# Will this change to a Trainium2 kernel pass its check?

The kernel runs 3 model parts in a row (gptneo, yuan, nllbd) on the 8 cores of one Trainium2 chip. It is written with Tile and Bass and kept as a source tree under src/, which a build step joins into one file. The check builds it, runs it in the instruction-level simulator with the race detector on, and compares the outputs with a reference. The source before the change passes.

## The change

~~~diff
--- a/src/schedule.py
+++ b/src/schedule.py
@@ -61,7 +61,7 @@
     env.warm.spin(50)
     small = yuan("small")
     own, gath = own_gath = neo_hand.settle(env, neo, got, second, parts)
-    cached.turn(11)
+    cached.turn(9)
     rstd = yuan_project.scale(env, gath, small)
     raw_qk = yuan_project.queries_keys(env, gath, qkv)
     held = rope.tiles(yuan)
~~~

## Review

The diff changes one argument in src/schedule.py, cached.turn(11) to cached.turn(9), between neo_hand.settle and the later queries_keys and rope.tiles calls. This look reads the code around that line: what is cached, and which later calls touch it again?

~~~text
$ cat -n src/schedule.py | sed -n '30,100p'
30	        with tc.manual_schedule(engines=ALL):
31	            layers(env)
32	def layers(env):
33	    nc = env.nc
34	    neo, yuan, nllbd = (Placer(env.arena, name, plan) for name, plan in (("neo", NEO), ("yuan", YUAN), ("nllbd", NLLBD)))
35	    x = neo("x")
36	    env.stream.load(x, (x[:], env.ins["gptneo_x"][:, :]))
37	    first, second = Table(env, "first", 0, 5), Table(env, "second", 1024, 5)
38	    first.add("gptneo_g_m", "gptneo_b_m", "gptneo_b_up")
39	    second.add("gptneo_b_down", "yuan_g_a", "yuan_cos", "yuan_sin")
40	    for block in COLUMNS:
41	        second.add(f"nllbd_g_{block}", f"nllbd_b_{block}", *(f"nllbd_{b}" for b in BIASES[block]))
42	    second.add("nllbd_b_ck", "nllbd_b_cv", "nllbd_b_o", "nllbd_b_co", "nllbd_b_down")
43	    first.load()
44	    ups, downs = neo_weights.load_up(env, neo), neo_weights.load_down(env, neo, second.as_load())
45	    qkv = yuan_weights.load_qkv(env, yuan)
46	    env.consts, env.warm = Consts(env), Warm(env)
47	    pid = nc.gpsimd.partition_id()
48	    xn = neo_norm.scales(env, neo, x)
49	    first.turn(halves=False)
50	    hT = neo_norm.turn(env, neo, first, xn)
51	    env.consts.later(env)
52	    hidT = neo_up.run(env, neo, first, hT, ups)
53	    cached = keys.Keys(env, yuan)
54	    part = neo_down.run(env, neo, hidT, downs)
55	    got = neo_hand.scatter(env, neo, part)
56	    second.turn()
57	    parts = neo_hand.own_parts(env, neo, x, second, pid)
58	    trig = rope.angles(env, yuan, second)
59	    output_bias = weights.residual_biases(env, nllbd, second)
60	    yuan_project.fold_gain(env, second, qkv, 0, 16)
61	    env.warm.spin(50)
62	    small = yuan("small")
63	    own, gath = own_gath = neo_hand.settle(env, neo, got, second, parts)
64	    cached.turn(11)
65	    rstd = yuan_project.scale(env, gath, small)
66	    raw_qk = yuan_project.queries_keys(env, gath, qkv)
67	    held = rope.tiles(yuan)
68	    q = rope.rotate(env, held, raw_qk, rstd, trig, 0)
69	    cached.begin(2)
70	    qT = rope.turn_queries(env, yuan, q)
71	    cached.keep()
72	    k = rope.rotate(env, held, raw_qk, rstd, trig, 1)
73	    raw, kept, p, copies = scores.banks(env), yuan("scores"), yuan("p"), yuan("copies")
74	    by_head = cached.by_head
75	    for i in range(4):
76	        scores.head(env, raw, by_head[0], qT, 0, i * P // 4, (i + 1) * P // 4)
77	        cached.turn()
78	    wo = yuan_weights.load_out(env, yuan)
79	    vals = [yuan_weights.load_values(env, yuan, g) for g in range(PIECES)]
80	    tiles = {}
81	    weights.load(env, nllbd, tiles, "w_a", "wo")
82	    own_scores = soft.own_scores(env, yuan, q, k, small)
83	    scores.keep(env, kept, raw, 0)
84	    scores.head(env, raw, by_head[1], qT, 1, 0, P // 4)
85	    soft.head(env, p, copies, scores.by_sequence(env, kept, 0), own_scores, small, 0)
86	    scores.head(env, raw, by_head[1], qT, 1, P // 4, P)
87	    scores.keep(env, kept, raw, 1)
88	    soft.head(env, p, copies, scores.by_sequence(env, kept, 1), own_scores, small, 1)
89	    raw_v = yuan_project.values_bank(env)
90	    yuan_project.values(env, raw_v, gath, qkv, 0, 10)
91	    spread, pz = soft.turn(env, copies), yuan("pz")
92	    yuan_project.values(env, raw_v, gath, qkv, 10, 16)
93	    v_new = yuan_project.new_values(env, yuan, raw_v, rstd)
94	    soft.spread(env, pz, spread, 0, OCTS // 4)
95	    diag = soft.diagonal(env, yuan, small)
96	    soft.spread(env, pz, spread, OCTS // 4, OCTS)
97	    mix = values.bank(env)
98	    for g in range(PIECES):
99	        values.piece(env, mix, vals[g], pz, g)
100	        if g == 0:
~~~

The lines showed cached is keys.Keys(env, yuan), made at line 53, with turn(11) (9 after the change), begin(2), keep() and four bare turn() calls following, lines 76 and 84 reading by_head. This look asks where the Keys class and its methods stand in src/.

~~~text
$ grep -rnE 'class Keys|def (begin|keep|turn|settle|finish)\b|keys\.|cached\.' src
src/gptneo/norm.py:16:def turn(env, place, table, xn):
src/gptneo/hand.py:20:def settle(env, place, got, table, parts):
src/nllbd/hand.py:24:def settle(env, place, got, residual, block):
src/nllbd/hand.py:36:def finish(env, place, got, residual):
src/nllbd/memory.py:4:def turn(env, place, tiles, i, memT):
src/nllbd/attend.py:5:def turn(env, place, name, in_, bias, bank, engine):
src/nllbd/hidden.py:4:def turn(env, place, held, bias):
src/schedule.py:53:    cached = keys.Keys(env, yuan)
src/schedule.py:64:    cached.turn(11)
src/schedule.py:69:    cached.begin(2)
src/schedule.py:71:    cached.keep()
src/schedule.py:74:    by_head = cached.by_head
src/schedule.py:77:        cached.turn()
src/common/vectors.py:24:    def turn(self, halves=True):
src/yuan/soft.py:29:def turn(env, copies):
src/yuan/hand.py:20:def settle(env, got, residual, own, half):
src/yuan/values.py:17:def finish(env, place, mix):
src/yuan/scores.py:9:def keep(env, kept, raw, h):
src/yuan/keys.py:8:class Keys:
src/yuan/keys.py:15:    def begin(self, n=1):
src/yuan/keys.py:33:    def keep(self):
src/yuan/keys.py:43:    def turn(self, n=1):
~~~

The previous lines name keys.Keys at src/schedule.py line 53, and the tree has a yuan placer. This look reads src/yuan/keys.py, if it lies there: what does turn do with its count, and what do begin and keep do?

~~~text
$ cat -n src/yuan/keys.py | sed -n '1,60p'
1	from src.common import evac
2	from src.common.kinds import BF16, P
3	from src.common.section import Ring
4	from src.yuan.config import HEADS, KEY_PIECES, PAST, POSITIONS, STAGES
5	from src.yuan.weights import load_keys
6	HALF = POSITIONS // 2
7	SETS = 3
8	class Keys:
9	    def __init__(self, env, place, ahead=STAGES):
10	        self.env, self.place = env, place
11	        self.stages = [load_keys(env, place, g) for g in range(ahead)]
12	        self.by_head, self.begun, self.open = [], 0, []
13	        self.turning = Ring(env, "turn", ("first", "second"), SETS)
14	        self.keeping = Ring(env, "keep", ("dve", "act"), SETS)
15	    def begin(self, n=1):
16	        env = self.env
17	        for _ in range(min(n, KEY_PIECES - self.begun)):
18	            g = self.begun
19	            self.begun += 1
20	            stage = self.stages[g]
21	            if g % (KEY_PIECES // HEADS) == 0:
22	                self.by_head.append(self.place(f"keys{len(self.by_head)}"))
23	            banks = [env.arena.bank(f"yuan_turn{g}_{i}", 4 + g % 2 * 2 + i, [P, HALF, P], BF16) for i in range(2)]
24	            guard, sems = self.turning.section({("first", 1): [banks[0]], ("second", 1): [banks[1], stage, env.consts.eye]})
25	            with guard:
26	                for i, role in enumerate(("first", "second")):
27	                    for k in range(HALF):
28	                        last = env.nc.tensor.transpose(banks[i][:, k, :], stage[:, i * HALF + k, :], env.consts.eye[:])
29	                    last.then_inc(sems[role], 1)
30	            self.open.append((g, banks, self.by_head[-1]))
31	            if len(self.stages) < KEY_PIECES:
32	                self.stages.append(load_keys(env, self.place, len(self.stages)))
33	    def keep(self):
34	        nc = self.env.nc
35	        for g, banks, keys in self.open:
36	            guard, sems = self.keeping.section({("dve", 1): [banks[0], keys], ("act", 1): [banks[1], keys]})
37	            with guard:
38	                for i, engine in enumerate(("dve", "act")):
39	                    first = g * POSITIONS % PAST + i * HALF
40	                    copied = evac.copy(nc, engine, keys[:, :, first : first + HALF], banks[i][:].rearrange("p s b -> p b s"))
41	                    copied.then_inc(sems[engine], 1)
42	        self.open = []
43	    def turn(self, n=1):
44	        for _ in range(min(n, KEY_PIECES - self.begun)):
45	            self.begin()
46	            self.keep()
~~~

The Keys lines answer: turn(n) repeats begin and keep up to KEY_PIECES minus begun, and begin adds a keysN tile to by_head when g % (KEY_PIECES // HEADS) is 0. src/schedule.py reads by_head[1] at line 84. What are KEY_PIECES, HEADS, STAGES, POSITIONS and PAST in src/yuan/config.py, which keys.py line 4 imports?

~~~text
$ cat -n src/yuan/config.py | sed -n '1,60p'
1	from src.common.kinds import CORES, P
2	D = 2048
3	KD = D // P
4	HEADS = 16 // CORES
5	E = 128
6	HE = HEADS * E
7	PAST = 128
8	EPS = 1e-6
9	SCALE = 0.088388348
10	C8 = ("core_a", "core_b", "hbm")
11	SHARDS = {
12	    "yuan_w_q": (None, C8),
13	    "yuan_w_k": (None, C8),
14	    "yuan_w_v": (None, C8),
15	    "yuan_k_past": (None, C8, None, None),
16	    "yuan_v_past": (None, C8, None, None),
17	    "yuan_w_o": (C8, None),
18	}
19	POSITIONS = 16
20	KEY_PIECES = HEADS * PAST // POSITIONS
21	STAGES = 8
22	PASSING, SHORT = 7, 1024
23	RUN = 8
24	SEQUENCES = 4
25	BLOCKS = SEQUENCES * HEADS
26	ROWS = P // BLOCKS
27	OCTS = P // SEQUENCES
28	PIECE = 2
29	PIECES = OCTS // PIECE
30	QKV_PIECE = 4
~~~

The config lines give HEADS 2, PAST 128, POSITIONS 16, so KEY_PIECES 2*128//16 = 16. Before: 11+2 = 13, then three effective turns reach 16. Now: 9+2+4 = 15. Hazards: piece 15 of keys1 never written; its stage load never consumed. Does anything else in src advance cached, and where are the keys tiles placed?

~~~text
$ grep -rnE 'cached|\bKeys\b|keys[01{]|by_head|load_keys|yuan_turn|KEY_PIECES|key_stage' src
src/schedule.py:53:    cached = keys.Keys(env, yuan)
src/schedule.py:64:    cached.turn(11)
src/schedule.py:69:    cached.begin(2)
src/schedule.py:71:    cached.keep()
src/schedule.py:74:    by_head = cached.by_head
src/schedule.py:76:        scores.head(env, raw, by_head[0], qT, 0, i * P // 4, (i + 1) * P // 4)
src/schedule.py:77:        cached.turn()
src/schedule.py:84:    scores.head(env, raw, by_head[1], qT, 1, 0, P // 4)
src/schedule.py:86:    scores.head(env, raw, by_head[1], qT, 1, P // 4, P)
src/yuan/config.py:20:KEY_PIECES = HEADS * PAST // POSITIONS
src/yuan/plan.py:3:from src.yuan.config import BLOCKS, E, HE, HEADS, KD, KEY_PIECES, PAST, PIECE, PIECES, POSITIONS, QKV_PIECE, OCTS, ROWS, RUN, SEQUENCES, STAGES
src/yuan/plan.py:35:    PLAN[f"keys{h}"] = ([P, P, PAST], BF16, "keys", h * 32 * KB)
src/yuan/plan.py:36:for g in range(KEY_PIECES):
src/yuan/weights.py:16:def load_keys(env, place, g):
src/yuan/keys.py:4:from src.yuan.config import HEADS, KEY_PIECES, PAST, POSITIONS, STAGES
src/yuan/keys.py:5:from src.yuan.weights import load_keys
src/yuan/keys.py:8:class Keys:
src/yuan/keys.py:11:        self.stages = [load_keys(env, place, g) for g in range(ahead)]
src/yuan/keys.py:12:        self.by_head, self.begun, self.open = [], 0, []
src/yuan/keys.py:17:        for _ in range(min(n, KEY_PIECES - self.begun)):
src/yuan/keys.py:21:            if g % (KEY_PIECES // HEADS) == 0:
src/yuan/keys.py:22:                self.by_head.append(self.place(f"keys{len(self.by_head)}"))
src/yuan/keys.py:23:            banks = [env.arena.bank(f"yuan_turn{g}_{i}", 4 + g % 2 * 2 + i, [P, HALF, P], BF16) for i in range(2)]
src/yuan/keys.py:30:            self.open.append((g, banks, self.by_head[-1]))
src/yuan/keys.py:31:            if len(self.stages) < KEY_PIECES:
src/yuan/keys.py:32:                self.stages.append(load_keys(env, self.place, len(self.stages)))
src/yuan/keys.py:44:        for _ in range(min(n, KEY_PIECES - self.begun)):
~~~

The grep answers: beginning calls on cached lie at src/schedule.py lines 64, 69 and 77 alone, and plan.py line 35 places keys0 and keys1 as 32 KB steps of a region named keys. Which bytes do the regions, the stages and other tiles share in src/yuan/plan.py?

~~~text
$ cat -n src/yuan/plan.py | sed -n '1,75p'
1	from src.common.arena import KB
2	from src.common.kinds import BF16, CORES, FP32, P
3	from src.yuan.config import BLOCKS, E, HE, HEADS, KD, KEY_PIECES, PAST, PIECE, PIECES, POSITIONS, QKV_PIECE, OCTS, ROWS, RUN, SEQUENCES, STAGES
4	PLAN = {
5	    "cos": ([P, 64], FP32, "const", 2368),
6	    "sin": ([P, 64], FP32, "const", 2624),
7	    "nsin": ([P, 64], FP32, "const", 2880),
8	    "wo": ([P, HEADS, 2048], BF16, "wo", 0),
9	    "rot_a": ([P, 4, E], FP32, "act", 0),
10	    "rot_b": ([P, 4, E], FP32, "act", 2 * KB),
11	    "qk": ([P, 4, E], BF16, "act", 4 * KB),
12	    "v_new": ([P, HEADS, E], BF16, "act", 5 * KB),
13	    "qT": ([P, P, HEADS], BF16, "act", 5 * KB + 512),
14	    "scores": ([P, HEADS, P], FP32, "act", 6 * KB),
15	    "p": ([P, HEADS, PAST], BF16, "act", 7 * KB),
16	    "copies": ([P, RUN, SEQUENCES, HEADS, ROWS], BF16, "act", 8 * KB + 512),
17	    "pz": ([P, OCTS, RUN, BLOCKS], BF16, "act", 20 * KB),
18	    "diag": ([P, HEADS, P], BF16, "act", 10 * KB + 512),
19	    "mixT": ([P, HEADS, P], BF16, "act", 11 * KB),
20	    "small": ([P, 32], FP32, "act", 11 * KB + 512),
21	    "scratch": ([P, E], FP32, "act", 2 * KB),
22	    "part0": ([P, CORES, P], BF16, "act", 12 * KB),
23	    "part1": ([P, CORES, P], BF16, "act", 14 * KB),
24	    "got0": ([P, CORES, P], BF16, "act", 16 * KB),
25	    "got1": ([P, CORES, P], BF16, "act", 18 * KB),
26	    "first": ([P, CORES, P], BF16, "act", 20 * KB),
27	    "rest": ([P, CORES, P], BF16, "act", 22 * KB),
28	    "own": ([P, 2, P], BF16, "act", 35 * KB + 512),
29	    "msg": ([P, 70], FP32, "act", 36 * KB),
30	    "gath": ([P, CORES, 70], FP32, "act", 36 * KB + 320),
31	}
32	for i in range(KD // QKV_PIECE):
33	    PLAN[f"qkv{i}"] = ([P, QKV_PIECE, 3, HE], BF16, "qkv", i * QKV_PIECE * 3 * HE * 2)
34	for h in range(HEADS):
35	    PLAN[f"keys{h}"] = ([P, P, PAST], BF16, "keys", h * 32 * KB)
36	for g in range(KEY_PIECES):
37	    PLAN[f"stage{g}"] = ([P, POSITIONS, E], BF16, "big", 32 * KB + g % STAGES * 4 * KB)
38	for g in range(PIECES):
39	    PLAN[f"vals{g}"] = ([P, PIECE, RUN, E], BF16, "big", g * 4 * KB)
~~~

The grep also named scores.head as the reader of by_head[1] at src/schedule.py lines 84 and 86. Does scores.head read all PAST positions of the keys tile, including 112 to 127 that piece 15 fills?

~~~text
$ cat -n src/yuan/scores.py | sed -n '1,45p'
1	from src.common import evac
2	from src.common.kinds import P
3	from src.yuan.config import HEADS
4	def banks(env):
5	    return [env.arena.bank(f"yuan_raw{h}", 2 + h, [P, P]) for h in range(HEADS)]
6	def head(env, raw, keys, qT, h, first=0, last=P):
7	    for b in range(first, last):
8	        env.nc.tensor.matmul(raw[h][:, b : b + 1], lhsT=keys[:, b, :], rhs=qT[:, b, h : h + 1], start=True, stop=True, skip_group_check=True)
9	def keep(env, kept, raw, h):
10	    evac.copy(env.nc, "act" if h else "dve", kept[:, h, :], raw[h][:])
11	def by_sequence(env, kept, h):
12	    out = env.arena.bank(f"yuan_by_row{h}", h, [P, P])
13	    env.nc.tensor.transpose(out[:], kept[:, h, :], env.consts.eye32[:])
14	    return out
~~~

These lines answer: scores.py line 8 reads keys[:, b, :], all 128 positions; piece 15 would fill 15*16%128 = 112 to 127. plan.py lines 37 and 39 put stage15 and vals15 both at big 60 KB (32+7*4, 15*4). Which lines of src/common define the arena and its regions?

~~~text
$ grep -rnE 'class |def |release|tile_critical|"keys"|"big"|overlap|memset|\.wait' src/common
src/common/warm.py:3:class Warm:
src/common/warm.py:4:    def __init__(self, env):
src/common/warm.py:7:        env.nc.vector.memset(self.zeros[:], 0.0)
src/common/warm.py:9:    def spin(self, n, bank=7):
src/common/section.py:1:class Ring:
src/common/section.py:2:    def __init__(self, env, name, roles, count):
src/common/section.py:5:    def section(self, finished):
src/common/section.py:9:        return self.env.tc.tile_critical(name=f"{self.name}{self.used}", done=done), sems
src/common/arena.py:4:def _stack(sizes):
src/common/arena.py:14:        ("big", 64 * KB),
src/common/arena.py:15:        ("keys", 64 * KB),
src/common/arena.py:23:class Arena:
src/common/arena.py:24:    def __init__(self, sbuf, psum):
src/common/arena.py:26:    def tile(self, name, shape, dtype, region, offset=0):
src/common/arena.py:33:    def bank(self, name, first, shape, dtype=FP32):
src/common/arena.py:39:class Placer:
src/common/arena.py:40:    def __init__(self, arena, prefix, plan):
src/common/arena.py:42:    def __call__(self, name, suffix=""):
src/common/stream.py:3:class Stream:
src/common/stream.py:4:    def __init__(self, env):
src/common/stream.py:8:    def load(self, tile, *pieces, run=None):
src/common/stream.py:11:    def hold(self, instruction):
src/common/stream.py:13:    def together(self, loads, side=None, run=None):
src/common/stream.py:23:        with tc.tile_critical(name=f"stream{self.loads}", done=done):
src/common/order.py:2:def wait_for(tc, later, earlier, why):
src/common/evac.py:2:def copy(nc, engine, out, in_):
src/common/evac.py:6:def scaled(nc, engine, out, in_, scale):
src/common/evac.py:11:def affine(nc, engine, out, in_, scale, bias):
src/common/evac.py:16:def shifted(nc, engine, out, in_, bias, relu=False):
src/common/consts.py:3:class Consts:
src/common/consts.py:4:    def __init__(self, env):
src/common/consts.py:11:        nc.vector.memset(self.ones[:], 1.0)
src/common/consts.py:15:        nc.vector.memset(self.minus_half[:], -0.5)
src/common/consts.py:16:        nc.gpsimd.memset(self.eye32[:], 0.0)
src/common/consts.py:19:    def later(self, env):
src/common/consts.py:21:        nc.gpsimd.memset(self.mask[:], 0.0)
src/common/vectors.py:3:class Table:
src/common/vectors.py:4:    def __init__(self, env, name, offset, bank):
src/common/vectors.py:9:        env.nc.vector.memset(self.rows[:], 0.0)
src/common/vectors.py:10:    def add(self, *names):
(69 lines in all)
~~~

The grep gave two regions, big and keys, of 64 KB each in arena.py lines 14 and 15, and a wrapper at line 26, but not how bytes are shared. How does Arena.tile hand out a region's bytes to a tile?

~~~text
$ cat -n src/common/arena.py | sed -n '1,60p'
1	from src.common.kinds import FP32, P, WIDTH
2	KB = 1024
3	REGIONS = {}
4	def _stack(sizes):
5	    at = 0
6	    for name, size in sizes:
7	        REGIONS[name] = (at, size)
8	        at += size
9	    return at
10	SBUF_BYTES = _stack(
11	    [
12	        ("const", 4 * KB),
13	        ("vectors", 4 * KB),
14	        ("big", 64 * KB),
15	        ("keys", 64 * KB),
16	        ("qkv", 24 * KB),
17	        ("wo", 8 * KB),
18	        ("act", 39 * KB),
19	    ]
20	)
21	BANK = 2 * KB
22	BANKS = 8
23	class Arena:
24	    def __init__(self, sbuf, psum):
25	        self.pools = (sbuf, psum)
26	    def tile(self, name, shape, dtype, region, offset=0):
27	        size = WIDTH[dtype]
28	        for n in shape[1:]:
29	            size *= n
30	        start, room = REGIONS[region]
31	        assert offset % 32 == 0 and offset + size <= room, f"{name}: {offset}+{size} bytes in {region} ({room})"
32	        return self.pools[0].tile(list(shape), dtype, name=name, tag=name, offset=start + offset)
33	    def bank(self, name, first, shape, dtype=FP32):
34	        size = WIDTH[dtype]
35	        for n in shape[1:]:
36	            size *= n
37	        assert shape[0] <= P and first * BANK + size <= BANKS * BANK, name
38	        return self.pools[1].tile(list(shape), dtype, name=name, tag=name, offset=first * BANK)
39	class Placer:
40	    def __init__(self, arena, prefix, plan):
41	        self.arena, self.prefix, self.plan = arena, prefix, plan
42	    def __call__(self, name, suffix=""):
43	        shape, dtype, region, offset = self.plan[name]
44	        return self.arena.tile(f"{self.prefix}_{name}{suffix}", shape, dtype, region, offset)
~~~

arena.py line 32 answers that tiles are placed at a fixed offset in a pool, but not how overlapping tiles are ordered. Which lines of src place other tiles in the keys region, whose contents positions 112 to 127 of keys1 might still hold?

~~~text
$ grep -rnE '"keys"|"big", (32|48|56|60|i|g|h|0)' src
src/gptneo/plan.py:22:    PLAN[f"up{k}"] = ([P, UP_PIECE, UNITS], BF16, "big", 32 * KB + k * UP_PIECE * UNITS * 2)
src/nllbd/plan.py:5:    "w_a": ([P, KD, 3 * HE], BF16, "keys", 0),
src/nllbd/plan.py:6:    "wo": ([P, D], BF16, "keys", 6 * KB),
src/nllbd/plan.py:7:    "w_c": ([P, KD, HE], BF16, "keys", 8 * KB),
src/nllbd/plan.py:8:    "wco": ([P, D], BF16, "keys", 10 * KB),
src/nllbd/plan.py:9:    "wck": ([P, KD, HE], BF16, "keys", 12 * KB),
src/nllbd/plan.py:10:    "wcv": ([P, KD, HE], BF16, "keys", 14 * KB),
src/nllbd/plan.py:11:    "w_m": ([P, KD, UNITS], BF16, "keys", 16 * KB),
src/nllbd/plan.py:12:    "down": ([P, KU, D], BF16, "keys", 24 * KB),
src/nllbd/plan.py:13:    "mem": ([P, SB, D], BF16, "keys", 32 * KB),
src/nllbd/plan.py:14:    "memT": ([P, KD, SOURCE], BF16, "keys", 38 * KB),
src/nllbd/plan.py:15:    "kcT": ([P, SOURCE], BF16, "keys", 44 * KB),
src/nllbd/plan.py:16:    "vc": ([P, SB, HE], BF16, "keys", 44 * KB + 768),
src/nllbd/plan.py:17:    "mid_a": ([P, KD, 3 * HE], BF16, "keys", 46 * KB),
src/nllbd/plan.py:18:    "mid_c": ([P, KD, HE], BF16, "keys", 52 * KB),
src/nllbd/plan.py:19:    "mid_m": ([P, KD, UNITS], BF16, "keys", 54 * KB),
src/nllbd/plan.py:48:PLAN["mean_a"] = ([P, COLUMNS["a"]], BF16, "keys", 62 * KB)
src/nllbd/plan.py:49:PLAN["mean_c"] = ([P, COLUMNS["c"]], BF16, "keys", 63 * KB + 512)
src/common/arena.py:15:        ("keys", 64 * KB),
src/yuan/plan.py:35:    PLAN[f"keys{h}"] = ([P, P, PAST], BF16, "keys", h * 32 * KB)
src/yuan/plan.py:37:    PLAN[f"stage{g}"] = ([P, POSITIONS, E], BF16, "big", 32 * KB + g % STAGES * 4 * KB)
src/yuan/plan.py:39:    PLAN[f"vals{g}"] = ([P, PIECE, RUN, E], BF16, "big", g * 4 * KB)
~~~

Does the Tile library in lib/concourse raise on a read of a tile region that no instruction wrote, or does the simulator report it?

~~~text
$ grep -rnE '(uninit|unwritten|never written|before (any )?write|without (a )?writ|not been written|stale|no writer|read before)' lib/concourse
(library or docs, not printed)
~~~

The src list answers: nothing but keys0, keys1 and nllbd tiles lies in keys. In lib, timeline_sim.py line 176 shows an option check_uninitialized_reads of CoreConfig, whose default is True; a Tile refusal was not shown. What does src/common/stream.py name for each load, such as that of vals15 on the bytes of the unread stage15?

~~~text
$ cat -n src/common/stream.py | sed -n '1,40p'
1	from src.common.order import wait_for
2	RING = 12
3	class Stream:
4	    def __init__(self, env):
5	        self.env = env
6	        self.sems = [env.tc.alloc_semaphore(f"stream{i}") for i in range(RING)]
7	        self.loads, self.gate = 0, None
8	    def load(self, tile, *pieces, run=None):
9	        self.together([(tile, pieces)], run=run)
10	        return tile
11	    def hold(self, instruction):
12	        self.gate = instruction
13	    def together(self, loads, side=None, run=None):
14	        tc, nc = self.env.tc, self.env.nc
15	        small = list(side[1]) if side else []
16	        share = -(-len(small) // len(loads))
17	        done, queue = {}, []
18	        for tile, pieces in [*loads, *([side] if side else [])]:
19	            sem = self.sems[self.loads % RING]
20	            self.loads += 1
21	            done[(sem, 16 * len(pieces))] = [tile]
22	            queue.append((sem, pieces))
23	        with tc.tile_critical(name=f"stream{self.loads}", done=done):
24	            if self.gate is not None:
25	                wait_for(tc, tc.active_crit_inst, self.gate, "the stream leaves the DMA engines to the exchange")
26	                self.gate = None
27	            for sem, pieces in queue[: len(loads)]:
28	                for out, src in pieces:
29	                    nc.sync.dma_start(out=out, in_=src, max_dma_last_dim=run).then_inc(sem, 16)
30	                for out, src in small[:share]:
31	                    nc.sync.dma_start(out=out, in_=src).then_inc(queue[-1][0], 16)
32	                small = small[share:]
~~~

stream.py lines 19 to 23 answer in part: each load names its tile and semaphore in done for tile_critical, but how the library orders vals15 after an unread stage15, and whether the 12-semaphore ring stays safe, those lines do not show. Does the missing sixteenth piece decide the check, as the lines read so far suggest?

## Verdict

1. The change lowers cached.turn(11) to cached.turn(9) at src/schedule.py line 64. config.py lines 4, 7, 19 and 20 give KEY_PIECES = 2*128//16 = 16.
2. Before: 11 pieces, plus begin(2) at line 69, make 13. The four turns at line 77 are capped by keys.py line 44, so three of them reach 16.
3. Now: 9+2+4 = 15. The grep over src shows no other caller that advances cached, so piece 15 is never begun or kept.
4. Piece 8 still appends keys1 (keys.py lines 21 and 22), so by_head[1] exists. Piece 15 would fill positions 15*16%128 = 112 to 127 of keys1 (lines 39 and 40).
5. src/schedule.py lines 84 and 86 call scores.head, and scores.py line 8 reads keys[:, b, :], all 128 positions for every b. Positions 112 to 127 are unwritten. plan.py line 35 puts keys1 at keys 32 KB; the other tenants in the grep are nllbd tiles, and the load at line 81 before the read names w_a and wo, placed at 0 and 6 KB.
6. timeline_sim.py line 176 has an option check_uninitialized_reads of CoreConfig, whose default is True, so a bad read is likely. No refusal by Tile was seen, nor excluded.
7. Open: stage15 is unread, and vals15 takes its bytes at big 60 KB (plan.py lines 37 and 39). stream.py line 21 registers its completion, but the library's ordering and the reuse of 12 semaphores were not read. Bank parity in keys.py line 23 against other bank users also stays open. The unwritten read weighs most.

Forecast: bad read.

## The check

~~~text
tile_stack_gptneo_yuan_nllbd.py: 42 modules, 1297 lines
E   concourse.bass_interp.WorkerFailure: Worker process crashed during simulation: 1 (exit code 1), 2 (exit code 1), 3 (exit code 1), 4 (exit code 1), 5 (exit code 1), 6 (exit code 1), 7 (exit code 1), 8 (exit code 1)
E   Worker 1 raised RuntimeError: Attempt to read data for sbuf tensor yuan_keys1_999 (id: 99) accessed memory that's partially uninitialized [len(self.mem_ids) = 195]
E   caused by RuntimeError: in instruction I-3784: OpDebugInfo(OpDebugInfoData { op_name: None, tensorizer_id: None, filename: Some("tile_stack_gptneo_yuan_nllbd.py"), lineno: Some(1012), bass_funcname: Some("yuan_scores__head"), kernel_name: Some("test_tile_stack_gptneo_yuan_nllbd:timed_kernel"), 
E   (The other workers' errors are in this exception's `raised`, and on stderr.)
1 failed
~~~

## Finding the cause

The check answered the last question: the read of yuan_keys1 in yuan_scores__head met partly uninitialised bytes, as piece 15 is missing. Moving pieces into the loop at src/schedule.py line 77 looks possible. How does src/common/section.py reuse the SETS semaphores, and does the number of pieces per loop step matter to it?

~~~text
$ cat -n src/common/section.py | sed -n '1,15p'
1	class Ring:
2	    def __init__(self, env, name, roles, count):
3	        self.env, self.name, self.used = env, name, 0
4	        self.sets = [{role: env.tc.alloc_semaphore(f"{name}_{role}{i}") for role in roles} for i in range(count)]
5	    def section(self, finished):
6	        sems = self.sets[self.used % len(self.sets)]
7	        self.used += 1
8	        done = {(sems[role], n): list(tiles) for (role, n), tiles in finished.items()}
9	        return self.env.tc.tile_critical(name=f"{self.name}{self.used}", done=done), sems
~~~

section.py lines 6 to 9 answer that sets are taken in turn by piece number, modulo SETS, so the count per loop step does not change which set a piece takes. Does letting the loop at src/schedule.py line 77 turn two pieces a step, with turn(9) kept, write all of keys1 before line 84?

The simulator names tensor yuan_keys1_999 as partly uninitialised, read in yuan_scores__head. KEY_PIECES is 16 (config.py line 20). With turn(9) at src/schedule.py line 64, begin(2) at line 69 and four single turns at line 77, the count ends at 9+2+4 = 15. Piece 15, which keys.py lines 39 and 40 copy to positions 112 to 127 of keys1, is thus never begun. scores.head at line 84 then multiplies with all 128 positions of keys1. The change from 11 to 9 set this off: before it, 11+2 left three pieces for the four turns. Two pieces per loop step take the count from 11 to 13, 15 and then 16, since keys.py line 44 caps the count, all before line 79 loads the vals tiles over the stages.

~~~diff
--- a/src/schedule.py
+++ b/src/schedule.py
@@ -74,7 +74,7 @@
     by_head = cached.by_head
     for i in range(4):
         scores.head(env, raw, by_head[0], qT, 0, i * P // 4, (i + 1) * P // 4)
-        cached.turn()
+        cached.turn(2)
     wo = yuan_weights.load_out(env, yuan)
     vals = [yuan_weights.load_values(env, yuan, g) for g in range(PIECES)]
     tiles = {}
~~~

The check likely passes: the loop finishes piece 15 before the scores of head 1, turn(9) stays before the scale, and banks 4 to 7 keep the same alternation by piece number. The remaining risk is a bank or semaphore order in the loop that the lines read did not show.

~~~text
tile_stack_gptneo_yuan_nllbd.py: 42 modules, 1297 lines
Relative error of output 0 in the simulator: 2.730e-03
Relative error of output 1 in the simulator: 4.072e-03
Relative error of output 2 in the simulator: 7.029e-03
1 passed
~~~

## Why

src/yuan/config.py line 20 gives KEY_PIECES = 16. In src/schedule.py, turn(9) at line 64, begin(2) at line 69 and four single turns at line 77 stop at 9+2+4 = 15 pieces. Piece 15, which Keys.keep would copy to positions 112 to 127 of keys1, is never begun, yet scores.head multiplies with all 128 positions of keys1. The simulator named yuan_keys1_999 as partially uninitialized in yuan_scores__head. With turn(9) kept and only the loop's call altered to turn(2), the kernel passed, which bears out the missing piece as the cause.

In these runs, the kernel whose calls on cached totalled 15 pieces failed, while the patched version, which issued all 16 pieces before the scores.head calls on by_head[1], passed.

Read before the verdict: src/schedule.py:30-100, src/yuan/keys.py:1-60, src/yuan/config.py:1-60, src/yuan/plan.py:1-75, src/yuan/scores.py:1-45, src/common/arena.py:1-60, src/common/stream.py:1-40.
